# Will this change to a Trainium2 kernel pass its check?

The kernel runs 3 model parts in a row (sdxl, openelm, qwen317) on the 8 cores of one Trainium2 chip. It is written with Tile and Bass and kept as a source tree under src/, which a build step joins into one file. The check builds it, runs it in the instruction-level simulator with the race detector on, and compares the outputs with a reference. The source before the change passes.

## The change

~~~diff
--- a/src/common/exchange.py
+++ b/src/common/exchange.py
@@ -1,27 +1,23 @@
 from contextlib import contextmanager
-from src.common.order import section
 from src.common.peers import arms, route
 ALL = [list(range(8))]
-def after(k, name):
-    with section(k, "after_" + name) as s:
-        s.pool.did(s.pool.eng.keepalive_nop([s.pool.eng.lower_ap(k.t[name][:])]))
-        s.finished(s.pool, name)
+def issue(cc, recv, sends, acquire, block=False):
+    inc = 0
+    for dst, src, kind, pattern, sizes in sends:
+        inc += cc.remote_dma_broadcast_einops(dst, src, remote_sem=recv, sizes=sizes or None, **{kind: pattern})
+    cc.wait_inc(recv, inc, acquire=acquire, block_collective=block)
 def send(k, sends, acquire, block=False):
     with k.tc.collective(replica_groups=ALL, shared_outs=acquire, sems=1) as cc:
-        (recv,) = cc.sems
-        inc = 0
-        for dst, src, kind, pattern, sizes in sends:
-            inc += cc.remote_dma_broadcast_einops(dst, src, remote_sem=recv, sizes=sizes or None, **{kind: pattern})
-        cc.wait_inc(recv, inc, acquire=acquire, block_collective=block)
+        issue(cc, *cc.sems, sends, acquire, block)
+def send_groups(k, groups):
+    with k.tc.collective(replica_groups=ALL, shared_outs=[ap for _, acquire in groups for ap in acquire], sems=len(groups)) as cc:
+        for recv, (sends, acquire) in zip(cc.sems, groups):
+            issue(cc, recv, sends, acquire)
 @contextmanager
-def around(k, sends, acquire, stream=None):
-    with k.tc.collective(replica_groups=ALL, shared_outs=acquire, sems=1, stream=stream) as cc:
-        (recv,) = cc.sems
+def around(k, sends, acquire):
+    with k.tc.collective(replica_groups=ALL, shared_outs=acquire, sems=1) as cc:
         yield
-        inc = 0
-        for dst, src, kind, pattern, sizes in sends:
-            inc += cc.remote_dma_broadcast_einops(dst, src, remote_sem=recv, sizes=sizes or None, **{kind: pattern})
-        cc.wait_inc(recv, inc, acquire=acquire)
+        issue(cc, *cc.sems, sends, acquire)
 def all_gather(k, pairs, block=False, apart=False):
     if apart:
         with k.tc.collective(replica_groups=ALL, shared_outs=[dst for dst, _ in pairs], sems=len(pairs)) as cc:
--- a/src/schedule.py
+++ b/src/schedule.py
@@ -16,7 +16,7 @@
     stream = plan(k)
     with k.tc.manual_schedule():
         stream.go("x", "qkv")
-        stream.go("mem", "wo", "wcq")
+        stream.go("ckv", "wo", "wcq")
         setup.load_first(k)
         with section(k, "constants") as s:
             consts.make(s)
@@ -25,8 +25,7 @@
         setup.load(k)
         attn.run(k)
         attn.exchange(k)
-        with cross_kv.exchange(k):
-            cross_kv.run(k)
+        cross_kv.run(k)
         stream.go("wco", "gate", "up", hold=["opR", "ckR", "cvR"])
         rows.run(k)
         ffn.gather(k)
--- a/src/sdxl/attn.py
+++ b/src/sdxl/attn.py
@@ -1,9 +1,10 @@
 from src.common.arena import BF16
 from src.common.consts import make_pairs
-from src.common.exchange import scatter_sums
+from src.common.exchange import send_groups, sums_to_owners
 from src.common.order import section
 from src.common.softmax import divide, exponentials, minus_max
 from src.common.warm import warm
+from src.sdxl import cross_kv
 from src.sdxl.config import SLOTS
 class Heads:
     def __init__(self, s):
@@ -72,33 +73,35 @@
 def run(k):
     with section(k, "attn") as s:
         make_pairs(s)
-        heads = Heads(s)
+        heads, source = Heads(s), cross_kv.Products(s)
         heads.scores(0)
         heads.scores(1)
         warm(s, 8, "attn")
         heads.normalize(0)
         for u in range(2, 10):
             heads.scores(u)
-            warm(s, 1 + u % 2, "attn")
+            if u < 4:
+                warm(s, 1 + u % 2, "attn")
+            source.go(0 if u < 4 else 2 if u == 6 else 4)
             heads.normalize(u - 1)
             heads.turn(u - 2)
             if u == 6:
                 heads.mix(0)
         heads.normalize(9)
+        put = source.take()
         heads.turn(8)
         heads.mix(1)
         heads.turn(9)
-        s.pe.wait(s.act, heads.exp[9])
-        s.pe.wait(s.act, heads.mixes[1])
+        s.pe.wait(s.act, max(put, heads.exp[9], heads.mixes[1]))
         heads.project(0, (0, 1))
         heads.mix(2)
         heads.project(1, (0, 1))
         heads.project(0, (2,))
         heads.project(1, (2,))
-        s.finished(s.pe, "qT", "kTo", "kTr", "vo", "vr", "P", "PT", "ident", "mixS", "s_wo")
+        s.finished(s.pe, "qT", "kTo", "kTr", "vo", "vr", "P", "PT", "ident", "mixS", "s_wo", "memT", "s_wckv")
         s.finished(s.act, "P", "PT", "mixS", "st2", *k.pair)
         s.finished(s.dve, "P", "PT", "st2", *k.pair)
 def exchange(k):
     t = k.t
-    scatter_sums(k, t["opR"], [t["opS0"], t["opS1"]], 2)
+    send_groups(k, [(sums_to_owners(t["opR"], [t["opS0"], t["opS1"]], 2), [t["opR"][:]]), cross_kv.sends(k)])
 
--- a/src/sdxl/cross.py
+++ b/src/sdxl/cross.py
@@ -4,8 +4,9 @@
 from src.common.warm import warm
 from src.sdxl.config import KT, SCALE
 GROUPS = ((0, 4), (4, 4), (8, 2))
-def turn_keys(s):
+def turn_keys(s, free):
     t, pe, act = s.k.t, s.pe, s.act
+    pe.wait(s.dve, free)
     ck = t["ckR"][:].rearrange("p r f -> p (r f)")
     for a, n, bank in ((0, 8, 0), (8, 2, 1)):
         view = t.bank("cross", "keys_turned", bank).bitcast(BF16).rearrange("p (k n) -> p k n", k=8)
@@ -13,18 +14,16 @@
             inst = pe.eng.transpose(view[:, i, :], ck[:, 128 * (a + i):128 * (a + i) + 128], t["ident"][:, :])
         n_ = pe.did(inst)
         act.take(pe, n_, t["ckT"][:, a:a + n, :], view[:, 0:n, :])
-def queries(s, n, free):
+def queries(s, n):
     t, pe, act, dve = s.k.t, s.pe, s.act, s.dve
     p = t.pair_of("cross", "queries")
     pe.wait(dve, n)
-    pe.wait(act)
     n = project(s, p, lambda i: t["h2T"][:, i, :], lambda i: t["s_wcq"][:, i, :], range(KT))
     s.ready(pe, n, t["s_wcq"])
     cq = halves(t["cq"][:])
     a = act.take(pe, n, cq[:, 0, :], p[:, 0, 0:320], SCALE)
     d = dve.take(pe, n, cq[:, 1, :], p[:, 1, 0:320], SCALE)
     ps = t.bank("cross", "queries_turned").bitcast(BF16)[:, 0:640].rearrange("p (j n) -> p j n", j=5)
-    pe.wait(dve, free)
     pe.wait(act, a)
     for j in range(5):
         if j == 2:
--- a/src/sdxl/cross_kv.py
+++ b/src/sdxl/cross_kv.py
@@ -1,50 +1,44 @@
-from contextlib import contextmanager
 from src.common.arena import BF16
-from src.common.exchange import after, around
 from src.common.fold import add_row, halves
 from src.common.order import section
 from src.sdxl.config import CKV, KT_MEM
+RUN = 4
+def turn(s, half):
+    t, n = s.k.t, KT_MEM // 2
+    ps = t.bank("ln1", "mem", half).bitcast(BF16).rearrange("p (k n) -> p k n", k=n)
+    for i in range(n):
+        g, j = divmod(n * half + i, RUN)
+        first = 128 * RUN * g + j
+        inst = s.pe.eng.transpose(ps[:, i, :], t["mem"][:, first:128 * RUN * (g + 1):RUN], t["ident"][:, :])
+    m = s.pe.did(inst)
+    return lambda: s.act.take(s.pe, m, t["memT"][:, n * half:n * half + n, :], ps)
+class Products:
+    def __init__(self, s):
+        self.s, self.i = s, 0
+        self.ps = s.k.t.bank("attn", "product")[:, 0:2 * CKV]
+    def go(self, n):
+        s, t = self.s, self.s.k.t
+        for kk in range(self.i, min(self.i + n, KT_MEM)):
+            inst = s.pe.eng.matmul(self.ps.rearrange("p (a n) -> p a n", a=2), t["memT"][:, kk, :], t["s_wckv"][:, :, kk, :], start=kk == 0, stop=kk == KT_MEM - 1)
+            if kk == KT_MEM - 1:
+                self.made = s.pe.did(inst)
+        self.i += n
+    def take(self):
+        n = self.s.act.take(self.s.pe, self.made, self.s.k.t["ckvS"][:, :], self.ps)
+        self.s.ready(self.s.act, n, self.s.k.t["ckvS"])
+        return n
 def spread(s, i, pair):
     n, lane = add_row(s, pair, s.k.t["rows6"][:, 2 + i, :], alone=True), (s.dve, s.act)[i % 2]
-    lane.wait(s.pe, n)
-    out, src = halves(s.k.t["norm4"][:, i, :]), pair[:, :, 0:320]
-    return lane, lane.did(lane.eng.tensor_copy(out, src) if lane is s.dve else lane.eng.copy(out, src))
+    return lane, lane.take(s.pe, n, halves(s.k.t["norm4"][:, i, :]), pair[:, :, 0:320])
 def run(k):
     t = k.t
-    with section(k, "cross_kv") as s:
-        pe, act, dve = s.pe, s.act, s.dve
-        spread(s, 0, t.pair_of("cross_kv", "rows", 0))
-        spread(s, 1, t.pair_of("cross_kv", "rows", 1))
-        put = []
-        for half in range(2):
-            ps = t.bank("cross_kv", "mem", half).bitcast(BF16).rearrange("p (k n) -> p k n", k=8)
-            for i in range(8):
-                kk = 8 * half + i
-                inst = pe.eng.transpose(ps[:, i, :], t["mem"][:, 128 * kk:128 * kk + 128], t["ident"][:, :])
-            n = pe.did(inst)
-            lane, out = (act, dve)[half], t["memT"][:, 8 * half:8 * half + 8, :]
-            lane.wait(pe, n)
-            put.append((lane, lane.did(lane.eng.tensor_copy(out, ps) if half else lane.eng.copy(out, ps))))
-        free = spread(s, 2, t.pair_of("cross_kv", "rows2", 0))
-        pe.wait(*put[0])
-        pe.wait(*put[1])
-        spread(s, 3, t.pair_of("cross_kv", "rows2", 1))
-        pe.wait(*free)
-        product = t.bank("cross_kv", "product")[:, 0:2 * CKV]
-        ps = product.rearrange("p (a n) -> p a n", a=2)
-        for kk in range(KT_MEM):
-            pe.wait(*put[kk // 8])
-            inst = pe.eng.matmul(ps, t["memT"][:, kk, :], t["s_wckv"][:, :, kk, :], start=kk == 0, stop=kk == KT_MEM - 1)
-        act.wait(pe, pe.did(inst))
-        act.copy(t["ckvS"][:, :], product)
-        s.finished(pe, t["mem"], t["memT"], t["s_wckv"], t["ident"], t["rows6"], t["lanes2"])
-        s.finished(act, t["memT"], t["ckvS"], t["norm4"], k.pair[1], k.pair[2], k.pair[3])
-        s.finished(dve, t["memT"], t["norm4"], k.pair[0], k.pair[2], k.pair[3])
-@contextmanager
-def exchange(k):
+    with section(k, "spread_rows") as s:
+        for i in range(4):
+            spread(s, i, t.pair_of("cross_kv", "rows", i))
+        s.finished(s.pe, "rows6", "lanes2")
+        s.finished(s.act, "norm4", *k.pair)
+        s.finished(s.dve, "norm4", *k.pair)
+def sends(k):
     t = k.t
-    sends = [(t[dst][:], t["ckvS"][:, CKV * i:CKV * i + CKV], "repeat", "R p f -> S p R f", {}) for i, dst in enumerate(("ckR", "cvR"))]
-    with around(k, sends, [t["ckR"][:], t["cvR"][:]], stream="source"):
-        yield
-        after(k, "s_wcq")
+    return [(t[dst][:], t["ckvS"][:, CKV * i:CKV * i + CKV], "repeat", "R p f -> S p R f", {}) for i, dst in enumerate(("ckR", "cvR"))], [t["ckR"][:], t["cvR"][:]]
 
--- a/src/sdxl/ln1.py
+++ b/src/sdxl/ln1.py
@@ -2,6 +2,7 @@
 from src.common.consts import turn_vectors, vec
 from src.common.kernel import Act, Alu
 from src.common.warm import warm
+from src.sdxl import cross_kv
 from src.sdxl.config import EPS
 def stats(s, x, st, bn):
     dve = s.dve
@@ -39,9 +40,13 @@
     t, st, dve = s.k.t, s.k.t["st1"], s.dve
     s.act.eng.preload_act_table_set("natural_log_exp_and_others")
     copy = turn_vectors(s, 0, t.bank("ln1", "vectors"))
-    warm(s, 10, "ln1")
-    found = [rstd(s, st[:, 4 * j:4 * j + 4], stats(s, t[f"x{j}"], st[:, 4 * j:4 * j + 4], st[:, 8 + 24 * j:32 + 24 * j].rearrange("p (a b) -> p a b", b=6)))
-             for j in range(2)]
+    warm(s, 5, "ln1")
+    put_mem = cross_kv.turn(s, 0)
+    found = []
+    for j in range(2):
+        found.append(rstd(s, st[:, 4 * j:4 * j + 4], stats(s, t[f"x{j}"], st[:, 4 * j:4 * j + 4], st[:, 8 + 24 * j:32 + 24 * j].rearrange("p (a b) -> p a b", b=6))))
+        if j == 0:
+            put_mem()
     normed = []
     for j in range(2):
         dve.wait(s.act, found[j])
@@ -50,5 +55,7 @@
     copied = copy()
     dve.wait(dve, copied)
     s.act.wait(dve, copied)
-    return turn(s, normed)
+    ready = turn(s, normed)
+    cross_kv.turn(s, 1)()
+    return ready
 
--- a/src/sdxl/loads.py
+++ b/src/sdxl/loads.py
@@ -1,14 +1,17 @@
 import concourse.bass as bass
 from src.common.stream import runs, tiles
+from src.sdxl.config import KT_MEM
+from src.sdxl.cross_kv import RUN
 def loads(k):
     t, ins = k.t, k.ins
     half, x = k.pid % 2, ins["sdxl_x"]
     out = {"x": []}
     for j in range(2):
         out["x"].append((t[f"x{j}"], t[f"x{j}"][:, :], x[bass.ds(half * 256 + 128 * j, 128), :]))
+    out["x"] += [(t["mem"], t["mem"][:, a:a + 1024], ins["sdxl_mem"][:, a:a + 1024]) for a in (0, 1024)]
     out["qkv"] = [(t["s_w" + n], t["s_w" + n][:].rearrange("p (g j) n -> p g j n", j=2), runs(ins["sdxl_w_" + n], 5, 2)) for n in "kvq"]
-    out["mem"] = [(t["mem"], t["mem"][:], ins["sdxl_mem"][:, :])]
-    out["mem"] += [(t["s_wckv"], t["s_wckv"][:, i], tiles(ins[n])) for i, n in enumerate(("sdxl_w_ck", "sdxl_w_cv"))]
+    out["ckv"] = [(t["s_wckv"], t["s_wckv"][:, i].rearrange("p (g j) n -> p g j n", j=RUN), runs(ins[n], KT_MEM // RUN, RUN))
+                  for i, n in enumerate(("sdxl_w_ck", "sdxl_w_cv"))]
     wo, dst = ins["sdxl_w_o"], t["s_wo"]
     out["wo"] = [(dst, dst[:, 0:2, :], tiles(wo[0:256, :])), (dst, dst[0:64, 2, :], wo[256:320, :])]
     for n in ("cq", "co"):
--- a/src/sdxl/plan.py
+++ b/src/sdxl/plan.py
@@ -1,13 +1,13 @@
 from src.common.arena import F32, BF16
 BANKS = {
-    "ln1": [("turned", (0, 1, 2), ()), ("vectors", (7,), ()), ("spare", (6,), ())],
+    "ln1": [("turned", (0, 1, 2), ()), ("vectors", (7,), ()), ("spare", (6,), ()), ("mem", (5, 3), ())],
     "qkv": [("spare", (6,), ()), ("k", (4, 5, 6), ("spare",)), ("v", (7, 0), ()), ("q", (1, 2, 3), ())],
-    "attn": [("scores", (0, 1), ()), ("turned", (2, 3), ()), ("mixed", (4, 5, 6), ()), ("spare", (7,), ()),
-             ("out0", (0, 1, 7), ("scores", "spare")), ("out1", (3, 4, 5), ("turned", "mixed"))],
-    "cross_kv": [("rows", (0, 1, 2, 3), ()), ("mem", (6, 7), ()), ("rows2", (4, 5, 6, 7), ("mem",)), ("product", (4,), ("rows2",))],
+    "attn": [("scores", (0, 1), ()), ("turned", (2, 3), ()), ("mixed", (4, 5, 4), ()), ("spare", (7,), ()), ("product", (6,), ()),
+             ("out0", (0, 1, 7), ("scores", "spare")), ("out1", (3, 5, 6), ("turned", "mixed", "product"))],
+    "cross_kv": [("rows", tuple(range(8)), ())],
     "rows": [("sums", (0, 1), ()), ("small", (2,), ()), ("turned", (3,), ()), ("vectors", (7,), ()), ("spare", (6,), ())],
-    "cross": [("keys_turned", (4, 5), ()), ("queries", (4, 5), ("keys_turned",)), ("queries_turned", (6,), ()), ("scores", (0, 1, 2), ()),
-              ("turned", (0, 1, 2), ("scores",)), ("spare", (3,), ()), ("mixed", (6, 7), ("queries_turned",)), ("next", (4, 5), ("queries",))],
+    "cross": [("keys_turned", (7, 6), ()), ("queries", (4, 5), ()), ("queries_turned", (6,), ("keys_turned",)), ("scores", (0, 1, 2), ()),
+              ("turned", (0, 1, 2), ("scores",)), ("spare", (3,), ()), ("mixed", (6, 7), ("queries_turned", "keys_turned")), ("next", (4, 5), ("queries",))],
     "ffn": [("spare", (7,), ()), ("ring", tuple(range(8)), ("spare",))],
     "sum": [("sums", (6, 7), ()), ("spare", (4,), ())],
 }
@@ -15,7 +15,7 @@
     ("s_wq", 0, [128, 10, 320], BF16, "setup", "s_self"),
     ("s_wk", 6400, [128, 10, 320], BF16, "setup", "s_self"),
     ("s_wv", 12800, [128, 10, 320], BF16, "setup", "s_self"),
-    ("s_wckv", 19200, [128, 2, 16, 160], BF16, "setup", "s_ckv"),
+    ("s_wckv", 19200, [128, 2, 16, 160], BF16, "setup", "s_self"),
     ("s_wo", 29440, [128, 3, 1280], BF16, "setup", "s_self"),
     *((f"opS{m}", 47360 + 2560 * m, [128, 1280], BF16, "s_self", "s_mix") for m in range(2)),
     ("s_wcq", 60160, [128, 10, 1280], BF16, "setup", "s_cq"),
@@ -31,8 +31,8 @@
     ("norm4", 161792, [128, 4, 640], BF16, "s_ckv", "s_rows"),
     ("xg", 199680, [128, 640], F32, "s_rows", "s_rows"),
     ("opR", 37120, [64, 8, 640], BF16, "s_self", "s_oproj"),
-    ("ckR", 141312, [128, 8, 160], BF16, "s_ckv", "s_rows"),
-    ("cvR", 143872, [128, 8, 160], BF16, "s_ckv", "s_rows"),
+    ("ckR", 141312, [128, 8, 160], BF16, "s_self", "s_rows"),
+    ("cvR", 143872, [128, 8, 160], BF16, "s_self", "s_rows"),
     ("h3Ra", 146432, [128, 8, 320], BF16, "s_ag", "s_ffn"),
     ("h3Rb", 151552, [128, 8, 320], BF16, "s_ag", "s_ffn"),
     ("rsR", 156672, [128, 8, 640], BF16, "s_rs", "e_in"),
@@ -51,9 +51,9 @@
     ("PT", 198656, [128, 2, 4, 256], BF16, "s_self", "s_self"),
     ("mixS", 202752, [128, 3, 256], BF16, "s_self", "s_self"),
     ("xr", 204800, [128, 640], BF16, "setup", "s_oproj"),
-    ("mem", 111360, [128, 2048], BF16, "setup", "s_ckv"),
-    ("memT", 115456, [128, 16, 128], BF16, "s_ckv", "s_ckv"),
-    ("ckvS", 146432, [128, 320], BF16, "s_ckv", "s_ckv"),
+    ("mem", 111360, [128, 2048], BF16, "setup", "s_self"),
+    ("memT", 115456, [128, 16, 128], BF16, "s_self", "s_self"),
+    ("ckvS", 146432, [128, 320], BF16, "s_self", "s_mix"),
     ("ckT", 179712, [128, 10, 128], BF16, "s_rows", "s_rows"),
     ("c_xn", 182272, [128, 640], BF16, "s_rows", "s_rows"),
     ("h2T", 183552, [128, 10, 64], BF16, "s_rows", "s_rows"),
--- a/src/sdxl/qkv.py
+++ b/src/sdxl/qkv.py
@@ -11,6 +11,7 @@
         s.finished(pool, "kTo")
         pool.did(pool.eng.memset(t["kTo"][64:128, 2, :], 0.0))
         ready = ln1.run(s)
+        mem_put = act.n
         warm(s, 2, "qkv")
         hT = lambda kk: t["hT"][:, kk, :]
         def project(what, i, m, n, lhs, rhs, lane, out, scale=None):
@@ -26,11 +27,12 @@
                     (dve, act)[j], t["vo"][:, j, :])
         s.ready(act, act.n, t["vo"])
         s.ready(dve, dve.n, t["vo"])
+        s.pe.wait(act, mem_put)
         for i, m in enumerate(SLOTS):
             cols = slice(128 * i, 128 * i + m)
             project("q", i, m, HALF, lambda kk: t["s_wq"][:, kk, cols], hT, (dve, act)[i % 2], t["qT"][0:m, i, :], SCALE)
-        s.finished(s.pe, "s_wq", "s_wk", "s_wv", "hT", "xn0", "xn1", "ident", "vstage0")
-        s.finished(act, "qT", "hT", "st1", "vecs0", "epsc", *k.pair)
+        s.finished(s.pe, "s_wq", "s_wk", "s_wv", "hT", "xn0", "xn1", "ident", "vstage0", "mem")
+        s.finished(act, "qT", "hT", "st1", "vecs0", "epsc", "memT", *k.pair)
         s.finished(dve, "qT", "hT", "st1", "vecs0", "x0", "x1", "xn0", "xn1", *k.pair)
 def exchange(k):
     t = k.t
--- a/src/sdxl/rows.py
+++ b/src/sdxl/rows.py
@@ -23,15 +23,14 @@
 def run(k):
     t = k.t
     with section(k, "rows") as s:
-        copy = turn_vectors(s, 1, t.bank("rows", "vectors"))
+        copied = turn_vectors(s, 1, t.bank("rows", "vectors"))()
         sums = t.pair_of("rows", "sums")
         warm(s, 6, "rows")
         start_from(s, sums, t["xr"], t["ident"], t["rows6"][:, 0, :])
         n = add_partial(s, sums)
-        cross.turn_keys(s)
         n, kept = norm(s, sums, n, 0, t["c_xn"], t["h2T"])
-        copied = copy()
-        q = cross.queries(s, n, copied)
+        cross.turn_keys(s, copied)
+        q = cross.queries(s, n)
         sums = t.pair_of("cross", "next")
         cross.attend(s, q, kept)
         n = project(s, sums, lambda i: t["cmT"][:, i, :], lambda i: t["s_wco"][:, i, :], range(KT), first=False)
~~~

## Review

The diff moves the cross key and value work of src/sdxl/cross_kv.py into src/sdxl/ln1.py and src/sdxl/attn.py and drops the stream named source. src/sdxl/plan.py holds the byte offsets, which the diff leaves as they are, and the banks and release stages, some of which it edits. This read is to find which tensors and banks lie at the offsets of mem, memT, ckvS, ckR and cvR, and in which release stages.

~~~text
$ cat -n src/sdxl/plan.py | sed -n '1,72p'
1	from src.common.arena import F32, BF16
2	BANKS = {
3	    "ln1": [("turned", (0, 1, 2), ()), ("vectors", (7,), ()), ("spare", (6,), ())],
4	    "qkv": [("spare", (6,), ()), ("k", (4, 5, 6), ("spare",)), ("v", (7, 0), ()), ("q", (1, 2, 3), ())],
5	    "attn": [("scores", (0, 1), ()), ("turned", (2, 3), ()), ("mixed", (4, 5, 6), ()), ("spare", (7,), ()),
6	             ("out0", (0, 1, 7), ("scores", "spare")), ("out1", (3, 4, 5), ("turned", "mixed"))],
7	    "cross_kv": [("rows", (0, 1, 2, 3), ()), ("mem", (6, 7), ()), ("rows2", (4, 5, 6, 7), ("mem",)), ("product", (4,), ("rows2",))],
8	    "rows": [("sums", (0, 1), ()), ("small", (2,), ()), ("turned", (3,), ()), ("vectors", (7,), ()), ("spare", (6,), ())],
9	    "cross": [("keys_turned", (4, 5), ()), ("queries", (4, 5), ("keys_turned",)), ("queries_turned", (6,), ()), ("scores", (0, 1, 2), ()),
10	              ("turned", (0, 1, 2), ("scores",)), ("spare", (3,), ()), ("mixed", (6, 7), ("queries_turned",)), ("next", (4, 5), ("queries",))],
11	    "ffn": [("spare", (7,), ()), ("ring", tuple(range(8)), ("spare",))],
12	    "sum": [("sums", (6, 7), ()), ("spare", (4,), ())],
13	}
14	REGIONS = [
15	    ("s_wq", 0, [128, 10, 320], BF16, "setup", "s_self"),
16	    ("s_wk", 6400, [128, 10, 320], BF16, "setup", "s_self"),
17	    ("s_wv", 12800, [128, 10, 320], BF16, "setup", "s_self"),
18	    ("s_wckv", 19200, [128, 2, 16, 160], BF16, "setup", "s_ckv"),
19	    ("s_wo", 29440, [128, 3, 1280], BF16, "setup", "s_self"),
20	    *((f"opS{m}", 47360 + 2560 * m, [128, 1280], BF16, "s_self", "s_mix") for m in range(2)),
21	    ("s_wcq", 60160, [128, 10, 1280], BF16, "setup", "s_cq"),
22	    ("s_wco", 85760, [128, 10, 1280], BF16, "setup", "s_rows"),
23	    ("s_wg", 0, [128, 10, 640], BF16, "s_mix", "s_ffn"),
24	    ("s_wu", 12800, [128, 10, 640], BF16, "s_mix", "s_ffn"),
25	    ("s_wdn", 111360, [128, 5, 1280], BF16, "s_mix", "s_ffn"),
26	    ("permS", 130304, [128, 128], BF16, "setup", "e_in"),
27	    ("stl", 132352, [128, 20], F32, "s_rows", "s_rows"),
28	    ("resid", 133376, [128, 640], F32, "s_oproj", "end"),
29	    ("rows6", 166912, [2, 6, 640], BF16, "setup", "s_rows"),
30	    ("row_down", 135936, [2, 640], BF16, "setup", "e_in"),
31	    ("norm4", 161792, [128, 4, 640], BF16, "s_ckv", "s_rows"),
32	    ("xg", 199680, [128, 640], F32, "s_rows", "s_rows"),
33	    ("opR", 37120, [64, 8, 640], BF16, "s_self", "s_oproj"),
34	    ("ckR", 141312, [128, 8, 160], BF16, "s_ckv", "s_rows"),
35	    ("cvR", 143872, [128, 8, 160], BF16, "s_ckv", "s_rows"),
36	    ("h3Ra", 146432, [128, 8, 320], BF16, "s_ag", "s_ffn"),
37	    ("h3Rb", 151552, [128, 8, 320], BF16, "s_ag", "s_ffn"),
38	    ("rsR", 156672, [128, 8, 640], BF16, "s_rs", "e_in"),
39	    ("y0R", 166912, [128, 8, 640], BF16, "s_ffn", "end"),
40	    *((f"x{j}", 156672 + 2560 * j, [128, 1280], BF16, "setup", "s_self") for j in range(2)),
41	    *((f"xn{j}", 161792 + 2560 * j, [128, 1280], BF16, "s_self", "s_self") for j in range(2)),
42	    ("st1", 132608, [128, 64], F32, "s_self", "s_self"),
43	    ("st2", 132864, [128, 30], F32, "s_self", "s_self"),
44	    ("hT", 177152, [128, 10, 256], BF16, "s_self", "s_self"),
45	    ("qT", 187392, [128, 3, 256], BF16, "s_self", "s_self"),
46	    ("kTo", 188928, [128, 3, 256], BF16, "s_self", "s_self"),
47	    ("kTr", 190464, [128, 3, 256], BF16, "s_self", "s_self"),
48	    ("vo", 192000, [128, 2, 320], BF16, "s_self", "s_self"),
49	    ("vr", 193280, [128, 2, 320], BF16, "s_self", "s_self"),
50	    ("P", 194560, [128, 4, 512], BF16, "s_self", "s_self"),
51	    ("PT", 198656, [128, 2, 4, 256], BF16, "s_self", "s_self"),
52	    ("mixS", 202752, [128, 3, 256], BF16, "s_self", "s_self"),
53	    ("xr", 204800, [128, 640], BF16, "setup", "s_oproj"),
54	    ("mem", 111360, [128, 2048], BF16, "setup", "s_ckv"),
55	    ("memT", 115456, [128, 16, 128], BF16, "s_ckv", "s_ckv"),
56	    ("ckvS", 146432, [128, 320], BF16, "s_ckv", "s_ckv"),
57	    ("ckT", 179712, [128, 10, 128], BF16, "s_rows", "s_rows"),
58	    ("c_xn", 182272, [128, 640], BF16, "s_rows", "s_rows"),
59	    ("h2T", 183552, [128, 10, 64], BF16, "s_rows", "s_rows"),
60	    ("cq", 184832, [128, 640], BF16, "s_rows", "s_rows"),
61	    ("cqT", 186112, [128, 10, 64], BF16, "s_rows", "s_rows"),
62	    ("cmT", 187392, [128, 10, 64], BF16, "s_rows", "s_rows"),
63	    ("cP", 194560, [128, 10, 128], BF16, "s_rows", "s_rows"),
64	    ("cPT", 197120, [128, 10, 128], BF16, "s_rows", "s_rows"),
65	    ("stc", 132864, [128, 32], F32, "s_rows", "s_rows"),
66	    ("f_xn", 177152, [128, 640], BF16, "s_rows", "s_rows"),
67	    ("h3S", 178432, [128, 10, 64], BF16, "s_rows", "s_ag"),
68	    ("hid", 187392, [128, 5, 512], BF16, "s_ffn", "s_ffn"),
69	    ("gel", 192512, [128, 2, 512], BF16, "s_ffn", "s_ffn"),
70	    *((f"rsS{m}", 194560 + 2560 * m, [128, 1280], BF16, "s_ffn", "s_rs") for m in range(4)),
71	    ("y0", 204800, [128, 640], BF16, "e_in", "end"),
72	]
~~~

The plan lines give ckR 141312, cvR 143872, ckvS 146432, mem 111360, memT 115456, and s_wdn at 111360 from s_mix. The question here is how src/common/order.py makes did, wait, take, ready and finished, since the change leans on those names for order between engines.

~~~text
$ cat -n src/common/order.py | sed -n '1,46p'
1	from contextlib import contextmanager
2	from concourse import mybir
3	class Lane:
4	    def __init__(self, name, eng, sem):
5	        self.name, self.eng, self.sem = name, eng, sem
6	        self.start()
7	    def start(self):
8	        self.n, self.seen = 0, {}
9	    def did(self, inst):
10	        inst.then_inc(self.sem, 1)
11	        self.n += 1
12	        return self.n
13	    def wait(self, lane, n=None):
14	        n = lane.n if n is None else n
15	        if self.seen.get(lane.name, 0) < n:
16	            self.eng.wait_ge(lane.sem, n)
17	            self.seen[lane.name] = n
18	    def copy(self, out, src, scale=None):
19	        if self.name == "act":
20	            return self.did(self.eng.copy(out, src) if scale is None else self.eng.activation(out, src, mybir.ActivationFunctionType.Copy, scale=scale))
21	        if scale is None:
22	            return self.did(self.eng.tensor_copy(out, src))
23	        return self.did(self.eng.tensor_scalar(out=out, in0=src, scalar1=scale, scalar2=None, op0=mybir.AluOpType.mult))
24	    def take(self, pe, n, out, src, scale=None):
25	        self.wait(pe, n)
26	        return self.copy(out, src, scale)
27	class Section:
28	    def __init__(self, k, done):
29	        self.k, self.done, self.last = k, done, []
30	        self.pe, self.act, self.dve, self.pool = (k.lanes[n] for n in ("pe", "act", "dve", "pool"))
31	        for lane in k.lanes.values():
32	            lane.start()
33	    def ready(self, lane, n, *tensors):
34	        self.done.setdefault((lane.sem, n), []).extend(t[:] for t in tensors)
35	    def finished(self, lane, *tensors):
36	        self.last.append((lane, [self.k.t[t] if isinstance(t, str) else t for t in tensors]))
37	    def close(self):
38	        for lane, tensors in self.last:
39	            self.ready(lane, lane.n, *tensors)
40	@contextmanager
41	def section(k, name):
42	    done = {}
43	    with k.tc.tile_critical(name=name, done=done):
44	        s = Section(k, done)
45	        yield s
46	        s.close()
~~~

order.py gives a counter per lane that starts again at 0 in each section. The question is what src/sdxl/attn.py does with banks and waits before the change.

~~~text
$ cat -n src/sdxl/attn.py | sed -n '1,80p'
1	from src.common.arena import BF16
2	from src.common.consts import make_pairs
3	from src.common.exchange import scatter_sums
4	from src.common.order import section
5	from src.common.softmax import divide, exponentials, minus_max
6	from src.common.warm import warm
7	from src.sdxl.config import SLOTS
8	class Heads:
9	    def __init__(self, s):
10	        self.s = s
11	        self.exp, self.norm, self.turned, self.put, self.mixes = {}, {}, {}, {}, {}
12	    def cols(self, u):
13	        st = self.s.k.t["st2"]
14	        return st[:, 3 * u:3 * u + 1], st[:, 3 * u + 1:3 * u + 2], st[:, 3 * u + 2:3 * u + 3]
15	    def scores(self, u):
16	        s, t = self.s, self.s.k.t
17	        hd, j = u // 2, u % 2
18	        i, rows = hd // 2, slice(64 * (hd % 2), 64 * (hd % 2) + 64)
19	        ps, (nmax, tot, _) = t.bank("attn", "scores", u % 2), self.cols(u)
20	        if u > 1:
21	            s.pe.wait(s.act, self.exp[u - 2])
22	        for half, keys in enumerate((t["kTo"], t["kTr"])):
23	            inst = s.pe.eng.matmul(ps[:, 256 * half:256 * half + 256], t["qT"][rows, i, 128 * j:128 * j + 128], keys[rows, i, :], start=True, stop=True)
24	        n = minus_max(s, s.pe.did(inst), ps, nmax)
25	        if u >= 4:
26	            s.act.wait(s.pe, self.turned[u - 4])
27	        self.exp[u] = exponentials(s, n, [ps], [t["P"][:, u % 4, :]], nmax, tot)
28	    def normalize(self, u):
29	        _, tot, inv = self.cols(u)
30	        self.norm[u] = divide(self.s, self.exp[u], [self.s.k.t["P"][:, u % 4, :]], tot, inv)
31	    def turn(self, u):
32	        s, t, hd, j = self.s, self.s.k.t, u // 2, u % 2
33	        pt = t.bank("attn", "turned", hd % 2).bitcast(BF16).rearrange("p (k n) -> p k n", k=4)
34	        s.pe.wait(s.dve, self.norm[u])
35	        if hd >= 2:
36	            s.pe.wait(*self.put[hd - 2])
37	        for kt in range(4):
38	            inst = s.pe.eng.transpose(pt[:, kt, 128 * j:128 * j + 128], t["P"][:, u % 4, 128 * kt:128 * kt + 128], t["ident"][:, :])
39	        self.turned[u] = s.pe.did(inst)
40	        if j:
41	            lane = s.dve if hd % 2 else s.act
42	            if hd >= 2:
43	                lane.wait(s.pe, self.mixed)
44	            self.put[hd] = lane, lane.take(s.pe, self.turned[u], t["PT"][:, hd % 2], pt)
45	    def mix(self, i):
46	        s, t, m = self.s, self.s.k.t, SLOTS[i]
47	        heads = range(2 * i, 2 * i + m // 64)
48	        for hd in heads:
49	            s.pe.wait(*self.put[hd])
50	        mp = t.bank("attn", "mixed", i)[:, 0:256]
51	        for kt in range(4):
52	            v = (t["vo"], t["vr"])[kt // 2][:, kt % 2, :]
53	            for hd in heads:
54	                p = 64 * (hd % 2)
55	                inst = s.pe.eng.matmul(mp[p:p + 64, :], v[:, 64 * hd:64 * hd + 64], t["PT"][:, hd % 2, kt, :], start=kt == 0, stop=kt == 3)
56	        self.mixed = s.pe.did(inst)
57	        order = lambda ap, axes: ap.rearrange(f"p ({axes}) -> p r m t", r=8, m=2)
58	        self.mixes[i] = s.act.take(s.pe, self.mixed, order(t["mixS"][0:m, i, :], "m r t"), order(mp[0:m, :], "r m t"))
59	    def project(self, m, slots):
60	        s, t, used = self.s, self.s.k.t, {}
61	        for n, ps in enumerate(t.banks("attn", f"out{m}")):
62	            a, width = 512 * n, min(512, 1280 - 512 * n)
63	            for i in slots:
64	                s.pe.wait(s.act, self.mixes[i])
65	                rows = SLOTS[i]
66	                inst = s.pe.eng.matmul(ps[:, 0:width], t["mixS"][0:rows, i, 128 * m:128 * m + 128], t["s_wo"][0:rows, i, a:a + width], start=i == 0, stop=i == 2)
67	            if slots[-1] == 2:
68	                lane = (s.dve, s.act)[(n + m) % 2]
69	                used[lane.name] = lane, lane.take(s.pe, s.pe.did(inst), t[f"opS{m}"][:, a:a + width], ps[:, 0:width])
70	        for lane, n in used.values():
71	            s.ready(lane, n, t[f"opS{m}"])
72	def run(k):
73	    with section(k, "attn") as s:
74	        make_pairs(s)
75	        heads = Heads(s)
76	        heads.scores(0)
77	        heads.scores(1)
78	        warm(s, 8, "attn")
79	        heads.normalize(0)
80	        for u in range(2, 10):
~~~

The question here is how src/sdxl/ln1.py uses the lanes, and where on the scalar engine the two new copies of memT will stand.

~~~text
$ cat -n src/sdxl/ln1.py | sed -n '1,53p'
1	from src.common.arena import BF16
2	from src.common.consts import turn_vectors, vec
3	from src.common.kernel import Act, Alu
4	from src.common.warm import warm
5	from src.sdxl.config import EPS
6	def stats(s, x, st, bn):
7	    dve = s.dve
8	    for i in range(4):
9	        n = dve.did(dve.eng.bn_stats(out=bn[:, i, :], in_=x[:, 320 * i:320 * i + 320]))
10	    dve.wait(dve, n)
11	    return dve.did(dve.eng.bn_aggr(out=st[:, 0:2], in_=bn))
12	def rstd(s, st, n):
13	    act, r = s.act, st[:, 2:3]
14	    act.wait(s.dve, n)
15	    act.wait(act, act.did(act.eng.activation(r, st[:, 1:2], Act.Ln, bias=s.k.eps[EPS])))
16	    return act.did(act.eng.activation(r, r, Act.Exp, scale=-0.5))
17	def turn(s, normed):
18	    k, t, pe, act, dve = s.k, s.k.t, s.pe, s.act, s.dve
19	    banks = t.banks("ln1", "turned")
20	    views = [b.bitcast(BF16).rearrange("p (k n) -> p k n", k=4) for b in banks]
21	    turned, ready = {}, {}
22	    for j in range(2):
23	        pe.wait(dve, normed[j])
24	        for kk in range(10):
25	            inst = pe.eng.transpose(views[kk // 4][:, kk % 4, 128 * j:128 * j + 128], t[f"xn{j}"][:, 256 * (kk // 2) + kk % 2:256 * (kk // 2) + 256:2], t["ident"][:, :])
26	            if kk % 4 == 3 or kk == 9:
27	                turned[kk // 4] = pe.did(inst)
28	    for kk in range(10):
29	        out, src = t["hT"][:, kk, :], views[kk // 4][:, kk % 4, :]
30	        g, b = (vec(k, name, 5 * (kk % 2) + kk // 2) for name in ("sdxl_g_a", "sdxl_b_a"))
31	        if kk < 4:
32	            act.wait(pe, turned[kk // 4])
33	            ready[kk] = act, act.did(act.eng.activation(out, src, Act.Identity, bias=b, scale=g))
34	        else:
35	            dve.wait(pe, turned[kk // 4])
36	            ready[kk] = dve, dve.did(dve.eng.tensor_scalar(out=out, in0=src, scalar1=g, scalar2=b, op0=Alu.mult, op1=Alu.add))
37	    return {kk: ready[kk] for kk in (4, 0, 5, 6, 1, 7, 2, 8, 3, 9)}
38	def run(s):
39	    t, st, dve = s.k.t, s.k.t["st1"], s.dve
40	    s.act.eng.preload_act_table_set("natural_log_exp_and_others")
41	    copy = turn_vectors(s, 0, t.bank("ln1", "vectors"))
42	    warm(s, 10, "ln1")
43	    found = [rstd(s, st[:, 4 * j:4 * j + 4], stats(s, t[f"x{j}"], st[:, 4 * j:4 * j + 4], st[:, 8 + 24 * j:32 + 24 * j].rearrange("p (a b) -> p a b", b=6)))
44	             for j in range(2)]
45	    normed = []
46	    for j in range(2):
47	        dve.wait(s.act, found[j])
48	        normed.append(dve.did(dve.eng.tensor_scalar(out=t[f"xn{j}"][:, :], in0=t[f"x{j}"][:, :], scalar1=st[:, 4 * j:4 * j + 1],
49	                                                    scalar2=st[:, 4 * j + 2:4 * j + 3], op0=Alu.subtract, op1=Alu.mult)))
50	    copied = copy()
51	    dve.wait(dve, copied)
52	    s.act.wait(dve, copied)
53	    return turn(s, normed)
~~~

The question here is which waits src/sdxl/qkv.py places around the projections on banks 4 to 7 and 0 to 3, since the mem turns now use banks 5 and 3 before them.

~~~text
$ cat -n src/sdxl/qkv.py | sed -n '1,37p'
1	from src.common.exchange import to_sibling
2	from src.common.matmul import accumulate
3	from src.common.order import section
4	from src.common.warm import warm
5	from src.sdxl import ln1
6	from src.sdxl.config import HALF, HEADS, SCALE, SLOTS
7	def run(k):
8	    t = k.t
9	    with section(k, "qkv") as s:
10	        act, dve, pool = s.act, s.dve, s.pool
11	        s.finished(pool, "kTo")
12	        pool.did(pool.eng.memset(t["kTo"][64:128, 2, :], 0.0))
13	        ready = ln1.run(s)
14	        warm(s, 2, "qkv")
15	        hT = lambda kk: t["hT"][:, kk, :]
16	        def project(what, i, m, n, lhs, rhs, lane, out, scale=None):
17	            ps = t.bank("qkv", what, i)[0:m, 0:n]
18	            lane.take(s.pe, accumulate(s, ps, lhs, rhs, ready, ready=ready), out, ps, scale)
19	        for i, m in enumerate(SLOTS):
20	            cols = slice(128 * i, 128 * i + m)
21	            project("k", i, m, HALF, lambda kk: t["s_wk"][:, kk, cols], hT, (act, dve)[i % 2], t["kTo"][0:m, i, :])
22	        s.ready(act, act.n, t["kTo"])
23	        s.ready(dve, dve.n, t["kTo"])
24	        for j in range(2):
25	            project("v", j, 128, 64 * HEADS, lambda kk: t["hT"][:, kk, 128 * j:128 * j + 128], lambda kk: t["s_wv"][:, kk, :],
26	                    (dve, act)[j], t["vo"][:, j, :])
27	        s.ready(act, act.n, t["vo"])
28	        s.ready(dve, dve.n, t["vo"])
29	        for i, m in enumerate(SLOTS):
30	            cols = slice(128 * i, 128 * i + m)
31	            project("q", i, m, HALF, lambda kk: t["s_wq"][:, kk, cols], hT, (dve, act)[i % 2], t["qT"][0:m, i, :], SCALE)
32	        s.finished(s.pe, "s_wq", "s_wk", "s_wv", "hT", "xn0", "xn1", "ident", "vstage0")
33	        s.finished(act, "qT", "hT", "st1", "vecs0", "epsc", *k.pair)
34	        s.finished(dve, "qT", "hT", "st1", "vecs0", "x0", "x1", "xn0", "xn1", *k.pair)
35	def exchange(k):
36	    t = k.t
37	    to_sibling(k, "siblings", [(t["kTr"], t["kTo"]), (t["vr"], t["vo"])])
~~~

qkv.py projects k to bank 5 behind the ready waits and q to bank 3, and the diff adds a wait on mem_put before q. Open hazards: remote writes to ckR, banks 6 and 7 in rows, semaphores of the joint collective. How src/common/stream.py issues the loads, on which engines and behind which waits, is the question here, since mem now travels in the group named x and s_wckv in a group named ckv.

~~~text
$ cat -n src/common/stream.py | sed -n '1,28p'
1	RING = 6
2	def tiles(w, p=128):
3	    return w.rearrange("(k p) n -> p k n", p=p)
4	def runs(w, groups, tiles):
5	    return w.rearrange("(g p j) n -> p g j n", g=groups, j=tiles)
6	class Stream:
7	    def __init__(self, k, loads):
8	        self.k, self.loads, self.i = k, loads, 0
9	        self.sems = [k.tc.alloc_semaphore(f"stream{i}") for i in range(RING)]
10	    def issue(self, done, steps):
11	        sp, counts = self.k.sp, [0] * RING
12	        for step in steps:
13	            for tensor, part, source in self.loads[step]:
14	                r = self.i % RING
15	                if counts[r]:
16	                    sp.wait_ge(self.sems[r], counts[r])
17	                sp.dma_start(out=part, in_=source).then_inc(self.sems[r], 16)
18	                counts[r] += 16
19	                done.setdefault((self.sems[r], counts[r]), []).append(tensor[:])
20	                self.i += 1
21	        return self.sems[r], counts[r]
22	    def go(self, *steps, hold=()):
23	        k, done = self.k, {}
24	        with k.tc.tile_critical(name="stream_" + steps[0], done=done):
25	            for name in hold:
26	                k.sp.keepalive_nop([k.sp.lower_ap(k.t[name][:])])
27	            last = self.issue(done, steps)
28	            done[last].extend(k.t[name][:] for name in hold)
~~~

The diff and runs pair column 512g+4p+j of mem with the same row of the weights, so the interleaving agrees. The question here is how src/common/exchange.py builds the old scatter_sums and whether sums_to_owners exists with fitting arguments.

~~~text
$ cat -n src/common/exchange.py | sed -n '1,48p'
1	from contextlib import contextmanager
2	from src.common.order import section
3	from src.common.peers import arms, route
4	ALL = [list(range(8))]
5	def after(k, name):
6	    with section(k, "after_" + name) as s:
7	        s.pool.did(s.pool.eng.keepalive_nop([s.pool.eng.lower_ap(k.t[name][:])]))
8	        s.finished(s.pool, name)
9	def send(k, sends, acquire, block=False):
10	    with k.tc.collective(replica_groups=ALL, shared_outs=acquire, sems=1) as cc:
11	        (recv,) = cc.sems
12	        inc = 0
13	        for dst, src, kind, pattern, sizes in sends:
14	            inc += cc.remote_dma_broadcast_einops(dst, src, remote_sem=recv, sizes=sizes or None, **{kind: pattern})
15	        cc.wait_inc(recv, inc, acquire=acquire, block_collective=block)
16	@contextmanager
17	def around(k, sends, acquire, stream=None):
18	    with k.tc.collective(replica_groups=ALL, shared_outs=acquire, sems=1, stream=stream) as cc:
19	        (recv,) = cc.sems
20	        yield
21	        inc = 0
22	        for dst, src, kind, pattern, sizes in sends:
23	            inc += cc.remote_dma_broadcast_einops(dst, src, remote_sem=recv, sizes=sizes or None, **{kind: pattern})
24	        cc.wait_inc(recv, inc, acquire=acquire)
25	def all_gather(k, pairs, block=False, apart=False):
26	    if apart:
27	        with k.tc.collective(replica_groups=ALL, shared_outs=[dst for dst, _ in pairs], sems=len(pairs)) as cc:
28	            counts = [cc.remote_dma_broadcast_einops(dst, src, remote_sem=recv, repeat="R p f -> S p R f") for recv, (dst, src) in zip(cc.sems, pairs)]
29	            for recv, count, (dst, _) in zip(cc.sems, counts, pairs):
30	                cc.wait_inc(recv, count, acquire=[dst], block_collective=True)
31	        return
32	    send(k, [(dst, src, "repeat", "R p f -> S p R f", {}) for dst, src in pairs], [dst for dst, _ in pairs], block)
33	def sums_to_owners(dst, tiles, parts):
34	    rows = 16 * parts
35	    return [(dst[rows * m:rows * m + rows].rearrange_multi_partition("(c t) r f -> c t r f", c=parts), src[:], "rearrange",
36	             "R (S t) (c f) -> S c t R f", dict(c=parts)) for m, src in enumerate(tiles)]
37	def scatter_sums(k, dst, tiles, parts):
38	    send(k, sums_to_owners(dst, tiles, parts), [dst[:]])
39	def scatter_around(k, dst, tiles, parts):
40	    return around(k, sums_to_owners(dst, tiles, parts), [dst[:]])
41	def to_sibling(k, name, pairs):
42	    with k.tc.collective(replica_groups=ALL, shared_outs=[dst[:] for dst, _ in pairs], sems=len(pairs), stream=name) as cc:
43	        for rank, arm in arms(k):
44	            keywords, engines = route(arm, rank, rank ^ 1)
45	            for recv, (dst, src) in zip(cc.sems, pairs):
46	                cc.remote_dma(dst[:], src[:], remote_sem=recv, **keywords)
47	            for recv, (dst, _) in zip(cc.sems, pairs):
48	                cc.wait_inc(recv, engines, acquire=[dst[:]])
~~~

The question here is which waits in src/sdxl/cross.py stand between the key turns, the queries, the scores and the mixed banks once the wait on act in queries is gone.

~~~text
$ cat -n src/sdxl/cross.py | sed -n '1,80p'
1	from src.common.arena import BF16
2	from src.common.fold import halves, project, start_from
3	from src.common.softmax import divide, exponentials, minus_max
4	from src.common.warm import warm
5	from src.sdxl.config import KT, SCALE
6	GROUPS = ((0, 4), (4, 4), (8, 2))
7	def turn_keys(s):
8	    t, pe, act = s.k.t, s.pe, s.act
9	    ck = t["ckR"][:].rearrange("p r f -> p (r f)")
10	    for a, n, bank in ((0, 8, 0), (8, 2, 1)):
11	        view = t.bank("cross", "keys_turned", bank).bitcast(BF16).rearrange("p (k n) -> p k n", k=8)
12	        for i in range(n):
13	            inst = pe.eng.transpose(view[:, i, :], ck[:, 128 * (a + i):128 * (a + i) + 128], t["ident"][:, :])
14	        n_ = pe.did(inst)
15	        act.take(pe, n_, t["ckT"][:, a:a + n, :], view[:, 0:n, :])
16	def queries(s, n, free):
17	    t, pe, act, dve = s.k.t, s.pe, s.act, s.dve
18	    p = t.pair_of("cross", "queries")
19	    pe.wait(dve, n)
20	    pe.wait(act)
21	    n = project(s, p, lambda i: t["h2T"][:, i, :], lambda i: t["s_wcq"][:, i, :], range(KT))
22	    s.ready(pe, n, t["s_wcq"])
23	    cq = halves(t["cq"][:])
24	    a = act.take(pe, n, cq[:, 0, :], p[:, 0, 0:320], SCALE)
25	    d = dve.take(pe, n, cq[:, 1, :], p[:, 1, 0:320], SCALE)
26	    ps = t.bank("cross", "queries_turned").bitcast(BF16)[:, 0:640].rearrange("p (j n) -> p j n", j=5)
27	    pe.wait(dve, free)
28	    pe.wait(act, a)
29	    for j in range(5):
30	        if j == 2:
31	            pe.wait(dve, d)
32	        inst = pe.eng.transpose(ps[:, j, :], t["cq"][:, 128 * j:128 * j + 128], t["ident"][:, :])
33	    n = dve.take(pe, pe.did(inst), t["cqT"][:].rearrange("p (c j) n -> p j c n", c=2), ps.rearrange("p j (c n) -> p j c n", c=2))
34	    pe.wait(dve, n)
35	    return n
36	def attend(s, q, kept):
37	    k, t, pe, act, dve = s.k, s.k.t, s.pe, s.act, s.dve
38	    st = t["stc"]
39	    nmax, tot, inv = st[:, 0:10], st[:, 10:20], st[:, 20:30]
40	    banks, turned_in = t.banks("cross", "scores"), t.banks("cross", "turned")
41	    cv = t["cvR"][:].rearrange("p r f -> p (r f)")
42	    scored, exps = [], []
43	    def softmax(g):
44	        b0, n = GROUPS[g]
45	        ps, m = scored[g]
46	        cols = slice(b0, b0 + n)
47	        m = minus_max(s, m, ps[:, 0:n, :], nmax[:, cols])
48	        exps.append(exponentials(s, m, [ps[:, b, :] for b in range(n)], [t["cP"][:, b, :] for b in range(b0, b0 + n)], nmax[:, cols], tot[:, cols]))
49	    def turn(g):
50	        b0, n = GROUPS[g]
51	        cols = slice(b0, b0 + n)
52	        pe.wait(dve, divide(s, exps[g], [t["cP"][:, b, :] for b in range(b0, b0 + n)], tot[:, cols], inv[:, cols]))
53	        pt = turned_in[g].bitcast(BF16).rearrange("p (b n) -> p b n", b=8)
54	        for b in range(n):
55	            inst = pe.eng.transpose(pt[:, b, :], t["cP"][:, b0 + b, :], t["ident"][:, :])
56	        return dve.take(pe, pe.did(inst), t["cPT"][:, b0:b0 + n, :], pt[:, 0:n, :])
57	    def mix(g, put):
58	        b0, n = GROUPS[g]
59	        pe.wait(dve, put)
60	        mp = t.bank("cross", "mixed", g // 2).rearrange("p (b n) -> p b n", b=8)
61	        lo = b0 - 8 * (g // 2)
62	        for b in range(n):
63	            for p in range(2):
64	                i = b0 + b
65	                inst = pe.eng.matmul(mp[64 * p:64 * p + 64, lo + b, :], cv[:, 128 * i + 64 * p:128 * i + 64 * p + 64], t["cPT"][:, i, 64 * p:64 * p + 64], start=True, stop=True)
66	        m = pe.did(inst)
67	        if g:
68	            a, b, src = ((0, 8, mp[:, 0:8, :]), (8, 10, mp[:, 0:2, :]))[g - 1]
69	            pe.wait(act, act.take(pe, m, t["cmT"][:, a:b, :], src))
70	    for (b0, n), bank in zip(GROUPS, banks):
71	        ps = bank.rearrange("p (b n) -> p b n", b=4)
72	        pe.wait(dve, q)
73	        for b in range(n):
74	            for p in range(2):
75	                rows = slice(64 * p, 64 * p + 64)
76	                inst = pe.eng.matmul(ps[rows, b, :], t["cqT"][rows, b0 + b, :], t["ckT"][rows, b0 + b, :], start=True, stop=True)
77	        scored.append((ps, pe.did(inst)))
78	    pe.wait(dve, kept)
79	    start_from(s, t.pair_of("cross", "next"), t["resid"], t["identf"], t["rows6"][:, 1, :])
80	    warm(s, 2, "cross")
~~~

The question here is which placed regions of the three plan files start between byte 110000 and 169999, to set them against mem, memT, ckR, cvR, ckvS and norm4.

~~~text
$ grep -rnE '1[1-6][0-9]{4}[ ,+]' src
src/sdxl/plan.py:25:    ("s_wdn", 111360, [128, 5, 1280], BF16, "s_mix", "s_ffn"),
src/sdxl/plan.py:26:    ("permS", 130304, [128, 128], BF16, "setup", "e_in"),
src/sdxl/plan.py:27:    ("stl", 132352, [128, 20], F32, "s_rows", "s_rows"),
src/sdxl/plan.py:28:    ("resid", 133376, [128, 640], F32, "s_oproj", "end"),
src/sdxl/plan.py:29:    ("rows6", 166912, [2, 6, 640], BF16, "setup", "s_rows"),
src/sdxl/plan.py:30:    ("row_down", 135936, [2, 640], BF16, "setup", "e_in"),
src/sdxl/plan.py:31:    ("norm4", 161792, [128, 4, 640], BF16, "s_ckv", "s_rows"),
src/sdxl/plan.py:34:    ("ckR", 141312, [128, 8, 160], BF16, "s_ckv", "s_rows"),
src/sdxl/plan.py:35:    ("cvR", 143872, [128, 8, 160], BF16, "s_ckv", "s_rows"),
src/sdxl/plan.py:36:    ("h3Ra", 146432, [128, 8, 320], BF16, "s_ag", "s_ffn"),
src/sdxl/plan.py:37:    ("h3Rb", 151552, [128, 8, 320], BF16, "s_ag", "s_ffn"),
src/sdxl/plan.py:38:    ("rsR", 156672, [128, 8, 640], BF16, "s_rs", "e_in"),
src/sdxl/plan.py:39:    ("y0R", 166912, [128, 8, 640], BF16, "s_ffn", "end"),
src/sdxl/plan.py:40:    *((f"x{j}", 156672 + 2560 * j, [128, 1280], BF16, "setup", "s_self") for j in range(2)),
src/sdxl/plan.py:41:    *((f"xn{j}", 161792 + 2560 * j, [128, 1280], BF16, "s_self", "s_self") for j in range(2)),
src/sdxl/plan.py:42:    ("st1", 132608, [128, 64], F32, "s_self", "s_self"),
src/sdxl/plan.py:43:    ("st2", 132864, [128, 30], F32, "s_self", "s_self"),
src/sdxl/plan.py:54:    ("mem", 111360, [128, 2048], BF16, "setup", "s_ckv"),
src/sdxl/plan.py:55:    ("memT", 115456, [128, 16, 128], BF16, "s_ckv", "s_ckv"),
src/sdxl/plan.py:56:    ("ckvS", 146432, [128, 320], BF16, "s_ckv", "s_ckv"),
src/sdxl/plan.py:65:    ("stc", 132864, [128, 32], F32, "s_rows", "s_rows"),
src/qwen317/plan.py:12:    ("q_hR", 147456, [128, 8, 192], BF16, "q_ag", "q_ffn"),
src/qwen317/plan.py:13:    ("q_rsR", 156672, [64, 8, 512], BF16, "q_rs", "q_sum"),
src/common/consts.py:13:    ("ident", 130048, [128, 128], BF16, "setup", "end"),
src/common/consts.py:14:    ("pair2", 130560, [128, 128], F32, "setup", "end"),
src/common/consts.py:15:    ("pair4", 131072, [128, 128], F32, "setup", "end"),
src/common/consts.py:16:    ("vecs0", 131584, [128, 20], F32, "s_self", "s_self"),
src/common/consts.py:17:    ("vecs1", 131680, [128, 50], F32, "s_rows", "end"),
src/common/consts.py:21:    ("lanes2", 132096, [2, 128], BF16, "setup", "e_in"),
src/openelm/plan.py:24:    ("kvR", 139776, [128, 3, 256], BF16, "e_kv", "e_attn"),
src/openelm/plan.py:25:    ("e_hRa", 150528, [128, 8, 192], BF16, "e_ag", "e_ffn"),
src/openelm/plan.py:26:    ("e_hRb", 153600, [128, 8, 192], BF16, "e_ag", "e_ffn"),
src/openelm/plan.py:27:    ("e_rsR", 156672, [128, 8, 384], BF16, "e_rs", "q_in"),
src/openelm/plan.py:29:    ("ste", 132352, [128, 32], F32, "e_in", "q_in"),
~~~

The plan lines show no new byte clash with ckR, cvR and ckvS. The question here is how the accumulate helper in src/common/matmul.py waits on the ready table, since the k projection writes bank 5 after the copy of mem.

~~~text
$ cat -n src/common/matmul.py | sed -n '1,34p'
1	from src.common.kernel import Alu
2	def accumulate(s, ps, lhs, rhs, steps, first=True, last=True, ready=None):
3	    steps = list(steps)
4	    for i in steps:
5	        if ready:
6	            s.pe.wait(*ready[i])
7	        inst = s.pe.eng.matmul(ps, lhs(i), rhs(i), start=first and i == steps[0], stop=last and i == steps[-1])
8	    return s.pe.did(inst) if last else None
9	def gated(s, banks, gate, up, tmp, free, out, func, gate_bias=None, up_bias=None):
10	    act, dve, (gq, gp, g), (uq, up_, u) = s.act, s.dve, gate, up
11	    act.wait(s.pe, g)
12	    act.wait(dve, free)
13	    a = act.did(act.eng.activation(tmp, gp, func, **({} if gate_bias is None else dict(bias=gate_bias))))
14	    dve.wait(s.pe, u)
15	    dve.wait(act, a)
16	    if up_bias is None:
17	        n = dve.did(dve.eng.tensor_tensor(out=out, in0=up_, in1=tmp, op=Alu.mult))
18	    else:
19	        n = dve.did(dve.eng.scalar_tensor_tensor(out=out, in0=up_, scalar=up_bias, in1=tmp, op0=Alu.add, op1=Alu.mult))
20	    if banks:
21	        banks.read(gq, act, a)
22	        banks.read(uq, dve, n)
23	    return n
24	def partial_sums(s, banks, lhs, w, steps, ready, tiles, lanes):
25	    for m, out in enumerate(tiles):
26	        used = {}
27	        for n, a in enumerate(range(0, out.shape[-1], 512)):
28	            width = min(512, out.shape[-1] - a)
29	            q, ps = banks.take()
30	            c = accumulate(s, ps[:, 0:width], lambda i: lhs(i, m), lambda i: w(i)[:, a:a + width], steps, ready=ready)
31	            lane = lanes[n % len(lanes)]
32	            used[lane.name] = banks.read(q, lane, lane.take(s.pe, c, out[:, a:a + width], ps[:, 0:width]))
33	        for lane, c in used.values():
34	            s.ready(lane, c, out)
~~~

The question here is the rest of run in src/sdxl/attn.py from line 80 as it stands before the change, with the finished lists and the last waits.

~~~text
$ cat -n src/sdxl/attn.py | sed -n '72,103p'
72	def run(k):
73	    with section(k, "attn") as s:
74	        make_pairs(s)
75	        heads = Heads(s)
76	        heads.scores(0)
77	        heads.scores(1)
78	        warm(s, 8, "attn")
79	        heads.normalize(0)
80	        for u in range(2, 10):
81	            heads.scores(u)
82	            warm(s, 1 + u % 2, "attn")
83	            heads.normalize(u - 1)
84	            heads.turn(u - 2)
85	            if u == 6:
86	                heads.mix(0)
87	        heads.normalize(9)
88	        heads.turn(8)
89	        heads.mix(1)
90	        heads.turn(9)
91	        s.pe.wait(s.act, heads.exp[9])
92	        s.pe.wait(s.act, heads.mixes[1])
93	        heads.project(0, (0, 1))
94	        heads.mix(2)
95	        heads.project(1, (0, 1))
96	        heads.project(0, (2,))
97	        heads.project(1, (2,))
98	        s.finished(s.pe, "qT", "kTo", "kTr", "vo", "vr", "P", "PT", "ident", "mixS", "s_wo")
99	        s.finished(s.act, "P", "PT", "mixS", "st2", *k.pair)
100	        s.finished(s.dve, "P", "PT", "st2", *k.pair)
101	def exchange(k):
102	    t = k.t
103	    scatter_sums(k, t["opR"], [t["opS0"], t["opS1"]], 2)
~~~

The question here is which bank and operands src/common/warm.py uses, since bank 6 now takes key turns.

~~~text
$ cat -n src/common/warm.py | sed -n '1,6p'
1	def warm(s, n, stage):
2	    ident = s.k.t["ident"]
3	    moving = ident[:, :].unsqueeze(1).broadcast_to([128, 4, 128])
4	    bank = s.k.t.bank(stage, "spare")
5	    for _ in range(n):
6	        s.pe.eng.matmul(bank, ident[:, :], moving, start=True, stop=True)
~~~

warm.py lines 4 to 6 show PE writes to the spare bank alone. The slot ring of the collectives was not opened and stays unread. Does the check agree that the changed kernel passes?

## Verdict

1. The change moves the mem turns into qkv, the key and value product into attn, and joins both exchanges in one collective with two semaphores.
2. Bank 5: the k projection waits for the act entries of ready (matmul.py 5-6, ln1.py 31-37), which follow put_mem on act. Bank 3: q waits for mem_put.
3. Attention: product holds bank 6, and mixed reuses bank 4. The wait for max(put, exp, mixes[1]) covers the act copies before out1 and mix(2); put[3], awaited in mix(1), covers bank 3.
4. Rows: bank 7 waits for copied; bank 6 held warm output, written by PE. The wait for a in queries covers the act copies of keys, so ckT, bank 6 and bank 7 are safe without the removed wait.
5. Values: column 512g+4p+j of mem meets the same weight row through runs.
6. Bytes: ckR, cvR and ckvS (146432 to 147072) meet no region listed for s_self or s_mix. memT and s_wckv are listed as finished.
7. The weightiest risk is the joint collective: each group has its own semaphore. The slot ring was not read and stays open; a failure there is weighed as unlikely.

Forecast: passes.

## The check

~~~text
tile_stack_sdxl_openelm_qwen317.py: 41 modules, 1600 lines
Relative error of output 0 in the simulator: 4.892e-03
Relative error of output 1 in the simulator: 6.229e-03
Relative error of output 2 in the simulator: 7.330e-03
1 passed
~~~

## What the pass rests on

The check agreed: its output says 1 passed, with three relative errors below 0.0074. The wait of PE on mem_put is the candidate for bank 3. Which exact line carries it, and does any other wait of PE on act stand between the mem copy and the q projections?

~~~text
$ cat -n src/sdxl/qkv.py | sed -n '7,39p'
7	def run(k):
8	    t = k.t
9	    with section(k, "qkv") as s:
10	        act, dve, pool = s.act, s.dve, s.pool
11	        s.finished(pool, "kTo")
12	        pool.did(pool.eng.memset(t["kTo"][64:128, 2, :], 0.0))
13	        ready = ln1.run(s)
14	        mem_put = act.n
15	        warm(s, 2, "qkv")
16	        hT = lambda kk: t["hT"][:, kk, :]
17	        def project(what, i, m, n, lhs, rhs, lane, out, scale=None):
18	            ps = t.bank("qkv", what, i)[0:m, 0:n]
19	            lane.take(s.pe, accumulate(s, ps, lhs, rhs, ready, ready=ready), out, ps, scale)
20	        for i, m in enumerate(SLOTS):
21	            cols = slice(128 * i, 128 * i + m)
22	            project("k", i, m, HALF, lambda kk: t["s_wk"][:, kk, cols], hT, (act, dve)[i % 2], t["kTo"][0:m, i, :])
23	        s.ready(act, act.n, t["kTo"])
24	        s.ready(dve, dve.n, t["kTo"])
25	        for j in range(2):
26	            project("v", j, 128, 64 * HEADS, lambda kk: t["hT"][:, kk, 128 * j:128 * j + 128], lambda kk: t["s_wv"][:, kk, :],
27	                    (dve, act)[j], t["vo"][:, j, :])
28	        s.ready(act, act.n, t["vo"])
29	        s.ready(dve, dve.n, t["vo"])
30	        s.pe.wait(act, mem_put)
31	        for i, m in enumerate(SLOTS):
32	            cols = slice(128 * i, 128 * i + m)
33	            project("q", i, m, HALF, lambda kk: t["s_wq"][:, kk, cols], hT, (dve, act)[i % 2], t["qT"][0:m, i, :], SCALE)
34	        s.finished(s.pe, "s_wq", "s_wk", "s_wv", "hT", "xn0", "xn1", "ident", "vstage0", "mem")
35	        s.finished(act, "qT", "hT", "st1", "vecs0", "epsc", "memT", *k.pair)
36	        s.finished(dve, "qT", "hT", "st1", "vecs0", "x0", "x1", "xn0", "xn1", *k.pair)
37	def exchange(k):
38	    t = k.t
39	    to_sibling(k, "siblings", [(t["kTr"], t["kTo"]), (t["vr"], t["vo"])])
~~~

The question here is where the act copy of the second mem half stands in src/sdxl/ln1.py relative to the act entries of the ready table that PE waits for.

~~~text
$ cat -n src/sdxl/ln1.py | sed -n '18,61p'
18	def turn(s, normed):
19	    k, t, pe, act, dve = s.k, s.k.t, s.pe, s.act, s.dve
20	    banks = t.banks("ln1", "turned")
21	    views = [b.bitcast(BF16).rearrange("p (k n) -> p k n", k=4) for b in banks]
22	    turned, ready = {}, {}
23	    for j in range(2):
24	        pe.wait(dve, normed[j])
25	        for kk in range(10):
26	            inst = pe.eng.transpose(views[kk // 4][:, kk % 4, 128 * j:128 * j + 128], t[f"xn{j}"][:, 256 * (kk // 2) + kk % 2:256 * (kk // 2) + 256:2], t["ident"][:, :])
27	            if kk % 4 == 3 or kk == 9:
28	                turned[kk // 4] = pe.did(inst)
29	    for kk in range(10):
30	        out, src = t["hT"][:, kk, :], views[kk // 4][:, kk % 4, :]
31	        g, b = (vec(k, name, 5 * (kk % 2) + kk // 2) for name in ("sdxl_g_a", "sdxl_b_a"))
32	        if kk < 4:
33	            act.wait(pe, turned[kk // 4])
34	            ready[kk] = act, act.did(act.eng.activation(out, src, Act.Identity, bias=b, scale=g))
35	        else:
36	            dve.wait(pe, turned[kk // 4])
37	            ready[kk] = dve, dve.did(dve.eng.tensor_scalar(out=out, in0=src, scalar1=g, scalar2=b, op0=Alu.mult, op1=Alu.add))
38	    return {kk: ready[kk] for kk in (4, 0, 5, 6, 1, 7, 2, 8, 3, 9)}
39	def run(s):
40	    t, st, dve = s.k.t, s.k.t["st1"], s.dve
41	    s.act.eng.preload_act_table_set("natural_log_exp_and_others")
42	    copy = turn_vectors(s, 0, t.bank("ln1", "vectors"))
43	    warm(s, 5, "ln1")
44	    put_mem = cross_kv.turn(s, 0)
45	    found = []
46	    for j in range(2):
47	        found.append(rstd(s, st[:, 4 * j:4 * j + 4], stats(s, t[f"x{j}"], st[:, 4 * j:4 * j + 4], st[:, 8 + 24 * j:32 + 24 * j].rearrange("p (a b) -> p a b", b=6))))
48	        if j == 0:
49	            put_mem()
50	    normed = []
51	    for j in range(2):
52	        dve.wait(s.act, found[j])
53	        normed.append(dve.did(dve.eng.tensor_scalar(out=t[f"xn{j}"][:, :], in0=t[f"x{j}"][:, :], scalar1=st[:, 4 * j:4 * j + 1],
54	                                                    scalar2=st[:, 4 * j + 2:4 * j + 3], op0=Alu.subtract, op1=Alu.mult)))
55	    copied = copy()
56	    dve.wait(dve, copied)
57	    s.act.wait(dve, copied)
58	    ready = turn(s, normed)
59	    cross_kv.turn(s, 1)()
60	    return ready
~~~

Lines 30 to 33 of qkv.py show that PE waits for mem_put there, and accumulate waits for the ready entries, which ln1.py makes at lines 33 to 37, before the copy at line 59. Without line 30, does the race detector find bank 3 unordered?

Line 30 of src/sdxl/qkv.py makes PE wait for the act copy of the second mem half (ln1.py line 59), which reads bank 3. The third q projection then writes bank 3. The ready waits reach act counts before that copy, and no other wait of PE on act stands in the lines read between. Without line 30 the PE write and the act read should be unordered, and the race detector should report them, even if the copy finishes long before.

~~~diff
--- a/src/sdxl/qkv.py
+++ b/src/sdxl/qkv.py
@@ -27,7 +27,6 @@
                     (dve, act)[j], t["vo"][:, j, :])
         s.ready(act, act.n, t["vo"])
         s.ready(dve, dve.n, t["vo"])
-        s.pe.wait(act, mem_put)
         for i, m in enumerate(SLOTS):
             cols = slice(128 * i, 128 * i + m)
             project("q", i, m, HALF, lambda kk: t["s_wq"][:, kk, cols], hT, (dve, act)[i % 2], t["qT"][0:m, i, :], SCALE)
~~~

A data race: the race detector likely stops the run with RaceCondition between the PE matmul of the third q projection and the act copy of mem from bank 3 (pair1).

~~~text
tile_stack_sdxl_openelm_qwen317.py: 41 modules, 1599 lines
E   concourse.bass_interp.WorkerRaceCondition: Worker process crashed during simulation: 1 (exit code 1), 2 (exit code 1), 3 (exit code 1), 4 (exit code 1), 5 (exit code 1), 6 (exit code 1), 7 (exit code 1), 8 (exit code 1)
E   Worker 1 raised bass_rust.PsumBankConflict: PSUM bank conflict (core 0): PE WRITE(pair1) and the earlier Activation READ(pair1) both use PSUM bank 3, partitions 0-31, and nothing orders them: the earlier instruction is Activation instruction #12 and engine PE is only synchronized with Activation instructions through #11. Two engines may not access one 2048-byte PSUM bank within the same 32-partition quadrant at the same time, reads included and whether or not their bytes overlap (here partitions 0-127 on Activation and 0-63 on PE): the bank is one single-ported RAM per partition and the hardware does not arbitrate. On trn2 the NEFF runs to completion and NRT reports TRAINIUM_NC_ERROR_TYPE_PSUM_COLLISION (NRT_EXEC_COMPLETED_WITH_ERR, code 1004), a colliding read can return corrupted data and a colliding Activation or DVE write is mostly dropped; measured for every pairing of a PE write, an Activation read or write and a DVE read or write in one block, clean across quadrants and across banks. Order the two with a semaphore wait, or put them on different banks. (neuron-cc's schedule
E   Prior Instruction I-378 : ACT TensorCopy wait:S[lane_pe]>=9 out=[dt.bfloat16@timed_kernel/memT_154_set+1024:[[2048, 128], [1, 1024]]] in=[dt.bfloat16@pair1_set+1024:[[2048, 128], [1, 1024]]]  update:S[lane_act]++1 layer=timed_kernel
E   Current Instruction I-475 :  PE Matmult out=[dt.float32@pair1_set+512:[[1024, 64], [1, 256]]] in=[dt.bfloat16@timed_kernel/hT_143_set+1024:[[2560, 128], [1, 256]], dt.bfloat16@timed_kernel/s_wq_111_set+1536:[[3200, 128], [1, 64]]] start_tensor_calc=True stop_tensor_calc=False tile_size=(128, 64) tile_position=(0, 0)  layer=timed_kernel
E   Prior READ AP: PhysicalAccessPattern(ap=[[2048, 128], [1, 1024]], offset=1024, dtype=dt.bfloat16, dynamic_ap_info=None, memref='pair1', memsetref='pair1_set', shape_register=None, bass_ap=None)
E   Current WRITE AP: PhysicalAccessPattern(ap=[[1024, 64], [1, 256]], offset=512, dtype=dt.float32, dynamic_ap_info=None, memref='pair1', memsetref='pair1_set', shape_register=None, bass_ap=None)
E   Prior Instruction Traceback:
E     File "test_sim_stack_sdxl_openelm_qwen317.py", line 1161, in test_tile_stack_sdxl_openelm_qwen317
E       _rtest()
E     File "test_sim_stack_sdxl_openelm_qwen317.py", line 867, in test_tile_stack_sdxl_openelm_qwen317
E       _ret = tile_stack_sdxl_openelm_qwen317_kernel(tc, ins, outs)
E     File "src/main.py:13, in tile_stack_sdxl_openelm_qwen317_kernel
E       schedule__run(common_kernel__Kernel(tc, ins, outs, schedule__STEPS))
E     File "src/schedule.py:23, in schedule__run
E       sdxl_qkv__run(k)
E     File "src/sdxl/qkv.py:13, in sdxl_qkv__run
E       ready = sdxl_ln1__run(s)
E     File "src/sdxl/ln1.py:59, in sdxl_ln1__run
E       sdxl_cross_kv__turn(s, 1)()
E     File "src/sdxl/cross_kv.py:14, in <lambda>
E       return lambda: s.act.take(s.pe, m, t["memT"][:, n * half:n * half + n, :], ps)
E     File "src/common/order.py:26, in take
E       return self.copy(out, src, scale)
E     File "src/common/order.py:20, in copy
E       return self.did(self.eng.copy(out, src) if scale is None else self.eng.activation(out, src, common_order__mybir.ActivationFunctionType.Copy, scale=scale))
E   Current Instruction Traceback:
E     File "test_sim_stack_sdxl_openelm_qwen317.py", line 1161, in test_tile_stack_sdxl_openelm_qwen317
E       _rtest()
E     File "test_sim_stack_sdxl_openelm_qwen317.py", line 867, in test_tile_stack_sdxl_openelm_qwen317
E       _ret = tile_stack_sdxl_openelm_qwen317_kernel(tc, ins, outs)
E     File "src/main.py:13, in tile_stack_sdxl_openelm_qwen317_kernel
E       schedule__run(common_kernel__Kernel(tc, ins, outs, schedule__STEPS))
E     File "src/schedule.py:23, in schedule__run
E       sdxl_qkv__run(k)
E     File "src/sdxl/qkv.py:32, in sdxl_qkv__run
E       project("q", i, m, sdxl_config__HALF, lambda kk: t["s_wq"][:, kk, cols], hT, (dve, act)[i % 2], t["qT"][0:m, i, :], sdxl_config__SCALE)
E     File "src/sdxl/qkv.py:19, in project
E       lane.take(s.pe, common_matmul__accumulate(s, ps, lhs, rhs, ready, ready=ready), out, ps, scale)
E     File "src/common/matmul.py:7, in common_matmul__accumulate
E       inst = s.pe.eng.matmul(ps, lhs(i), rhs(i), start=first and i == steps[0], stop=last and i == steps[-1])
E   (The other workers' errors are in this exception's `raised`, and on stderr.)
1 failed
~~~

## Why

In src/sdxl/ln1.py line 59, act copies the second half of the turned mem from PSUM bank 3 (pair1) into memT, and the third q projection in src/sdxl/qkv.py line 33 writes that bank on PE. Line 30 makes PE wait for mem_put, the act count after that copy; with it the check passed. With line 30 removed, worker 1 raised PsumBankConflict: the copy was Activation instruction #12, and PE was synchronized only through #11. The runs isolate this wait alone; the joint collective, the other bank changes and the changed release stages are borne out only by the pass as a whole.

Within one section, where act read a PSUM bank that PE wrote next, a PE wait reaching that read held, and synchronization only through the act instruction before it failed.

Read before the verdict: src/sdxl/plan.py:1-72, src/common/order.py:1-46, src/sdxl/attn.py:1-80, src/sdxl/ln1.py:1-53, src/sdxl/qkv.py:1-37, src/common/stream.py:1-28, src/common/exchange.py:1-48, src/sdxl/cross.py:1-80, src/common/matmul.py:1-34, src/sdxl/attn.py:72-103, src/common/warm.py:1-6.
